# Will this change to a Trainium2 kernel pass its check?

The kernel runs 3 model parts in a row (fnetb, mingru, cerebras) on the 8 cores of one Trainium2 chip. It is written with Tile and Bass and kept as a source tree under src/, which a build step joins into one file. The check builds it, runs it in the instruction-level simulator with the race detector on, and compares the outputs with a reference. The source before the change passes.

## The change

~~~diff
--- a/src/plan.py
+++ b/src/plan.py
@@ -28,8 +28,8 @@
     rows.insert(rows.index(down[3]), lambda: core.stream.keep(DEEP))
     deep, shallow = (lambda: core.stream.keep(DEEP)), (lambda: core.stream.keep(DEPTH))
     rows += [*gates[1:3], shallow, *gates[3:], *keys(2, 4), *y, *o, *keys(4, 7), deep, *gated[:2], *early(0, 2), *keys(7, 10), *gated[2:], shallow]
-    rows += [*gated_down, *early(2, 4), deep, *early(4, 8), *keys(10, 14), shallow, *keys(14, 16), *heads[:2], ("block sent",), *heads[2:3], ("rows sent",)]
-    rows += [*heads[3:6], *later(8, 12), *heads[6:], *later(12, 16), *dense[:4]]
+    rows += [*gated_down, *early(2, 4), deep, *early(4, 8), *keys(10, 14), shallow, *keys(14, 16), *later(8, 10), ("block sent",), *heads[:2], ("rows sent",)]
+    rows += [*heads[2:6], *later(10, 12), *heads[6:], *later(12, 16), *dense[:4]]
     rows += [("mixed",), lambda: core.stream.cut_at(SHORT), *dense[4:7], ("summed",), *dense[7:9], lambda: core.stream.cut_at(RUN), *dense[9:]]
     core.stream.list(rows)
 
--- a/src/schedule.py
+++ b/src/schedule.py
@@ -126,29 +126,29 @@
     wait(c.ACT, *c.rows_sent)
     ready = turn_over(c, 2, summed, mingru.EPS, False, mem["xt0"], mingru.MLP_GAIN, keep=mem["keep"], idle=16, function=F.Silu)
     counts = gated.up(c, mem["xt0"], ready)
+    preload(c, F.Sqrt)
     c.stream.pump()
     sums.send(c, 3, blocks.product(c, 0, counts), s=0)
     c.marks["block sent"] = c.sum_sent
     c.stream.pump()
-    second = blocks.product(c, 1, counts)
-    c.keys.flip("adadada")
-    return second
-def hand_over(c, second):
+    c.keys.flip("adadadada")
+    return counts
+def hand_over(c, counts):
     summed = sums.receive(c, 3)
     rows = c.mem["rows"]
     a, d = sums.copy(c, 0, rows, [n for _, n in summed])
+    c.second = blocks.product(c, 1, counts)
     wait(c.POOL, *c.links.cast.now)
     wait(c.POOL, c.act, a)
     wait(c.POOL, c.dve, d)
     of = lambda t, r: t[64 * (r % 2) : 64 * (r % 2) + 64]
     c.marks["rows sent"] = c.pool, c.links.fan_out(c.links.rows, c.mem["row_in"][:], lambda r: of(rows[:], r))
     c.stream.pump()
-    counted = norm.stats(c, [rows[:, 0:384], rows[:, 384:768]], cerebras.EPS, True, [(c.act, a), (c.dve, d)])
-    wait(c.POOL, *counted[0])
+    counted = norm.stats(c, [rows[:, 0:384], rows[:, 384:768]], cerebras.EPS, True, [(c.act, a), (c.dve, d)], quick=True)
+    wait(c.POOL, *counted[1])
     stat = c.mem["stat"][:, 0:4]
     v = c.links.fan_out(c.links.stats, c.mem["stat_in"][:, 0:4], lambda r: of(stat, r), (c.links.rows, c.links.stats))
     x_slice, row_in = c.mem["x_slice"], c.mem["row_in"]
-    c.second_sent = c.dve, sums.send(c, 4, second)[1]
     c.sliced = c.links.swap(c.links.slices, lambda h: x_slice[64 * h : 64 * h + 64, :], lambda r: row_in[:, 192 * (r % 4) : 192 * (r % 4) + 192])
     c.holds(c.pool, *c.names("rows", "row_in", "x_slice", "stat", "stat_in"))
     c.holds(c.dve, rows)
@@ -156,10 +156,11 @@
 def attention(c, arrived):
     mem = c.mem
     c.stream.pump()
-    c.keys.flip("aaaaaaaddad")
+    c.keys.flip("adadadada")
     assert c.keys.n == BANKS
     c.stream.pump()
     normalized = intake.normalize(c, arrived)
+    c.second_sent = c.dve, sums.send(c, 4, c.second)[1]
     warm(c, 24)
     ready = intake.flip(c, normalized)
     warm(c, 6)
~~~

## Review

The diff moves the second product and the send of sum 4, replaces counted[0] with counted[1] under a new quick argument, and reorders rows in src/plan.py. What do the functions around the hunk in src/schedule.py do in order, and which waits stand around hand_over and attention?

~~~text
$ cat -n src/schedule.py | sed -n '95,174p'
95	    warm(c, 26)
96	    flipped = flip(c, mem["xt1"], [(c.dve, norm.diagonal(c, counted))], mem["keep"], mem["diag"], mingru.GAIN)
97	    c.keys.flip("dddd")
98	    ready = sums.share(c, 1, mem["xt1"], flipped)
99	    send_rows(c, 0, lambda r: mem["keep"][:])
100	    c.holds(c.dve, mem["keep"])
101	    c.holds(c.act, mem["keep"])
102	    preload(c, F.Sigmoid)
103	    gates.forget_and_feed(c, mem["xt1"], 0, ready[0])
104	    begun = sides.begin(c, mem["xt1"])
105	    gates.forget_and_feed(c, mem["xt1"], 1, ready[1])
106	    joined = carry.join(c, scan.ends(c))
107	    sided = sides.end(c, mem["xt1"], begun)
108	    carry.exchange(c, joined)
109	    c.stream.pump()
110	    c.late = Late(c.ACT, c.rank_on_act)
111	    prepared = trail.prepare(c, sided)
112	    c.keys.flip("aaaaaaaa")
113	    received = carry.receive(c)
114	    c.keys.flip("aaaaa")
115	    counts = trail.trail(c, carry.combine(c, received), prepared)
116	    c.stream.pump()
117	    product = lambda s: out.product(c, s, "go", 6, lambda f: (c.dve, counts[s, f]), "out_bias")
118	    sums.send(c, 2, product(1))
119	    preload(c, F.Sqrt)
120	    product(0)
121	def gated_part(c):
122	    mem = c.mem
123	    c.keys.flip("adada")
124	    summed = sums.receive(c, 2)
125	    c.stream.pump()
126	    wait(c.ACT, *c.rows_sent)
127	    ready = turn_over(c, 2, summed, mingru.EPS, False, mem["xt0"], mingru.MLP_GAIN, keep=mem["keep"], idle=16, function=F.Silu)
128	    counts = gated.up(c, mem["xt0"], ready)
129	    c.stream.pump()
130	    sums.send(c, 3, blocks.product(c, 0, counts), s=0)
131	    c.marks["block sent"] = c.sum_sent
132	    c.stream.pump()
133	    second = blocks.product(c, 1, counts)
134	    c.keys.flip("adadada")
135	    return second
136	def hand_over(c, second):
137	    summed = sums.receive(c, 3)
138	    rows = c.mem["rows"]
139	    a, d = sums.copy(c, 0, rows, [n for _, n in summed])
140	    wait(c.POOL, *c.links.cast.now)
141	    wait(c.POOL, c.act, a)
142	    wait(c.POOL, c.dve, d)
143	    of = lambda t, r: t[64 * (r % 2) : 64 * (r % 2) + 64]
144	    c.marks["rows sent"] = c.pool, c.links.fan_out(c.links.rows, c.mem["row_in"][:], lambda r: of(rows[:], r))
145	    c.stream.pump()
146	    counted = norm.stats(c, [rows[:, 0:384], rows[:, 384:768]], cerebras.EPS, True, [(c.act, a), (c.dve, d)])
147	    wait(c.POOL, *counted[0])
148	    stat = c.mem["stat"][:, 0:4]
149	    v = c.links.fan_out(c.links.stats, c.mem["stat_in"][:, 0:4], lambda r: of(stat, r), (c.links.rows, c.links.stats))
150	    x_slice, row_in = c.mem["x_slice"], c.mem["row_in"]
151	    c.second_sent = c.dve, sums.send(c, 4, second)[1]
152	    c.sliced = c.links.swap(c.links.slices, lambda h: x_slice[64 * h : 64 * h + 64, :], lambda r: row_in[:, 192 * (r % 4) : 192 * (r % 4) + 192])
153	    c.holds(c.pool, *c.names("rows", "row_in", "x_slice", "stat", "stat_in"))
154	    c.holds(c.dve, rows)
155	    return v
156	def attention(c, arrived):
157	    mem = c.mem
158	    c.stream.pump()
159	    c.keys.flip("aaaaaaaddad")
160	    assert c.keys.n == BANKS
161	    c.stream.pump()
162	    normalized = intake.normalize(c, arrived)
163	    warm(c, 24)
164	    ready = intake.flip(c, normalized)
165	    warm(c, 6)
166	    q, k = heads.query_and_key(c, ready)
167	    preload(c, F.Exp)
168	    multiplied = scores.multiply(c, q, k)
169	    blocks.second(c)
170	    scored = scores.cached(c, c.keys, q)
171	    new = scores.new(c, multiplied)
172	    c.stream.pump()
173	    d, a, spread = weights.rows(c, scored, new)
174	    v = heads.value(c)
~~~

Lines 146 to 152 showed stats waited through counted[0], and the old send of sum 4 before links.swap; the new one follows intake.normalize. The diff calls sums.send, sums.receive and sums.copy: which semaphores, counts and PSUM tiles do they use in src/common/sums.py?

~~~text
$ cat -n src/common/sums.py | sed -n '1,70p'
1	from src.common.tick import wait
2	def product(core, s, terms):
3	    c, counts = core, []
4	    for h in (0, 1):
5	        for i, (lhsT, rhs, ready) in enumerate(terms):
6	            if ready:
7	                wait(c.PE, *ready)
8	            ins = c.PE.matmul(c.bank[2 * s + h][:, 0:384], lhsT=lhsT, rhs=rhs(h), start=i == 0, stop=i == len(terms) - 1)
9	        counts.append(c.pe.by(ins))
10	    c.holds(c.pe, c.bank[2 * s], c.bank[2 * s + 1])
11	    return counts
12	def copy(core, s, out, counts):
13	    c = core
14	    wait(c.ACT, c.pe, counts[0])
15	    a = c.act.by(c.ACT.copy(out[:, 0:384], c.bank[2 * s][:, 0:384]))
16	    wait(c.DVE, c.pe, counts[1])
17	    d = c.dve.by(c.DVE.tensor_copy(out[:, 384:768], c.bank[2 * s + 1][:, 0:384]))
18	    c.holds(c.act, out, c.bank[2 * s])
19	    c.holds(c.dve, out, c.bank[2 * s + 1])
20	    return a, d
21	def send(core, e, counts, s=1):
22	    c, out, into = core, core.mem["send"], core.mem[f"recv{e}"]
23	    for eng in (c.ACT, c.DVE):
24	        wait(eng, *c.links.sent.now)
25	    a, d = copy(c, s, out, counts)
26	    wait(c.POOL, c.act, a)
27	    wait(c.POOL, c.dve, d)
28	    c.sum_sent = c.pool, c.links.to_pair(c.links.pair[e], c.links.sent, into[:], out[:])
29	    c.holds(c.pool, into, out)
30	    return a, d
31	def receive(core, e):
32	    c, counts, came = core, [], core.mem[f"recv{e}"]
33	    wait(c.PE, *c.links.pair[e].now)
34	    for h in (0, 1):
35	        ins = c.PE.matmul(c.bank[h][:, 0:384], lhsT=c.mem["ident"][:], rhs=came[:, 384 * h : 384 * h + 384], start=False, stop=True, skip_group_check=True)
36	        counts.append((c.pe, c.pe.by(ins)))
37	    c.holds(c.pe, came, c.mem["ident"], c.bank[0], c.bank[1])
38	    return counts
39	def share(core, e, xt, ready):
40	    c = core
41	    for tick, n in ready:
42	        wait(c.POOL, tick, n)
43	    c.links.to_pair(c.links.shared[e], c.links.lent, xt[:, 1], xt[:, 0])
44	    c.holds(c.pool, xt)
45	    return [ready, [c.links.shared[e].now]]
~~~

src/common/sums.py line 8 showed product with s=1 writing c.bank[2] and c.bank[3], line 25 copying them; lines 22 to 28 showed c.links.sent and mem["send"] shared by each send. Which lines of src/ use the banks, the stat tiles, quick, second_sent, block sent, rows sent and keys.flip?

~~~text
$ grep -rnE 'bank\[|quick|def stats|second_sent|sum_sent|"(block|rows) sent"|def preload|keys\.flip|"stat"|sums\.send|warm\(c|\.marks' src
src/schedule.py:49:    warm(c, 36)
src/schedule.py:59:    sums.send(c, 0, columns.product(c, 1, ready))
src/schedule.py:69:    sums.send(c, 1, down.product(c, 1, xt, hid[1]))
src/schedule.py:76:    counted = norm.stats(c, pieces, eps, centred, ready, keep, quick=True)
src/schedule.py:77:    warm(c, idle)
src/schedule.py:84:    warm(c, 12)
src/schedule.py:90:    c.keys.flip("a")
src/schedule.py:91:    kept = finish.rows(c, norm.stats(c, norm.halves(c), fnetb.EPS, True, summed, quick=True))
src/schedule.py:92:    c.keys.flip("aaaaaa")
src/schedule.py:94:    c.keys.flip("a")
src/schedule.py:95:    warm(c, 26)
src/schedule.py:97:    c.keys.flip("dddd")
src/schedule.py:112:    c.keys.flip("aaaaaaaa")
src/schedule.py:114:    c.keys.flip("aaaaa")
src/schedule.py:118:    sums.send(c, 2, product(1))
src/schedule.py:123:    c.keys.flip("adada")
src/schedule.py:130:    sums.send(c, 3, blocks.product(c, 0, counts), s=0)
src/schedule.py:131:    c.marks["block sent"] = c.sum_sent
src/schedule.py:134:    c.keys.flip("adadada")
src/schedule.py:144:    c.marks["rows sent"] = c.pool, c.links.fan_out(c.links.rows, c.mem["row_in"][:], lambda r: of(rows[:], r))
src/schedule.py:148:    stat = c.mem["stat"][:, 0:4]
src/schedule.py:151:    c.second_sent = c.dve, sums.send(c, 4, second)[1]
src/schedule.py:153:    c.holds(c.pool, *c.names("rows", "row_in", "x_slice", "stat", "stat_in"))
src/schedule.py:159:    c.keys.flip("aaaaaaaddad")
src/schedule.py:163:    warm(c, 24)
src/schedule.py:165:    warm(c, 6)
src/schedule.py:187:    warm(c, 90)
src/schedule.py:190:    warm(c, 12)
src/schedule.py:193:    warm(c, 30)
src/common/sums.py:8:            ins = c.PE.matmul(c.bank[2 * s + h][:, 0:384], lhsT=lhsT, rhs=rhs(h), start=i == 0, stop=i == len(terms) - 1)
src/common/sums.py:10:    c.holds(c.pe, c.bank[2 * s], c.bank[2 * s + 1])
src/common/sums.py:15:    a = c.act.by(c.ACT.copy(out[:, 0:384], c.bank[2 * s][:, 0:384]))
src/common/sums.py:17:    d = c.dve.by(c.DVE.tensor_copy(out[:, 384:768], c.bank[2 * s + 1][:, 0:384]))
src/common/sums.py:18:    c.holds(c.act, out, c.bank[2 * s])
src/common/sums.py:19:    c.holds(c.dve, out, c.bank[2 * s + 1])
src/common/sums.py:28:    c.sum_sent = c.pool, c.links.to_pair(c.links.pair[e], c.links.sent, into[:], out[:])
src/common/sums.py:35:        ins = c.PE.matmul(c.bank[h][:, 0:384], lhsT=c.mem["ident"][:], rhs=came[:, 384 * h : 384 * h + 384], start=False, stop=True, skip_group_check=True)
src/common/sums.py:37:    c.holds(c.pe, came, c.mem["ident"], c.bank[0], c.bank[1])
src/common/flip.py:16:            ins = c.PE.matmul(c.bank[h][:, 128 * i : 128 * i + 128], lhsT=rows[:, 128 * j : 128 * j + 128], rhs=by[:], start=True, stop=True)
src/common/flip.py:23:            piece, gains = c.bank[0][:].rearrange("p (j t) -> p j t", j=4), c.columns.span(gain, 0, 4)
(164 lines in all)
~~~

That list, cut at 40 of 164 lines, showed quick=True at src/schedule.py 76 and 91 and no reader of second_sent or definition of stats. Which file defines stats, normalize and product of blocks, and who reads second_sent and the marks?

~~~text
$ grep -rnE 'def (stats|normalize|second|product|flip|swap|fan_out|to_pair|warm|preload|wait|receive|query_and_key|apply)\(|second_sent|(core|c)\.marks|c\.sliced|core\.sliced|Sqrt|\["stat"\]' src
src/schedule.py:62:    preload(c, F.Sqrt)
src/schedule.py:70:    preload(c, F.Sqrt)
src/schedule.py:119:    preload(c, F.Sqrt)
src/schedule.py:131:    c.marks["block sent"] = c.sum_sent
src/schedule.py:144:    c.marks["rows sent"] = c.pool, c.links.fan_out(c.links.rows, c.mem["row_in"][:], lambda r: of(rows[:], r))
src/schedule.py:148:    stat = c.mem["stat"][:, 0:4]
src/schedule.py:151:    c.second_sent = c.dve, sums.send(c, 4, second)[1]
src/schedule.py:152:    c.sliced = c.links.swap(c.links.slices, lambda h: x_slice[64 * h : 64 * h + 64, :], lambda r: row_in[:, 192 * (r % 4) : 192 * (r % 4) + 192])
src/schedule.py:178:    preload(c, F.Sqrt)
src/common/sums.py:2:def product(core, s, terms):
src/common/sums.py:31:def receive(core, e):
src/common/flip.py:11:def flip(core, xt, ready, rows, by, gain, bias=None):
src/common/norm.py:6:IDENTITY, SQRT = mybir.ActivationFunctionType.Identity, mybir.ActivationFunctionType.Sqrt
src/common/norm.py:9:def stats(core, pieces, eps, centred, ready=(), keep=None, of="", quick=False):
src/common/norm.py:62:    c, st, diag = core, core.mem["stat"], core.mem["diag"]
src/common/stream.py:55:            if row[0] in c.marks:
src/common/stream.py:56:                wait(c.SP, *c.marks[row[0]])
src/common/stream.py:57:            return row[0] in c.marks
src/common/tick.py:15:def wait(eng, tick, value):
src/common/exchange.py:29:    def to_pair(self, arrived, read, theirs, mine):
src/common/exchange.py:68:    def fan_out(self, arrived, theirs, mine, await_=()):
src/common/exchange.py:76:    def swap(self, arrived, theirs, mine):
src/common/ready.py:2:def warm(core, n):
src/common/ready.py:12:def preload(core, function):
src/fnetb/down.py:2:def product(core, s, xt, ready):
src/fnetb/columns.py:2:def product(core, s, ready):
src/fnetb/finish.py:7:    c, st, V, counts = core, core.mem["stat"], core.DVE, []
src/fnetb/finish.py:20:    c, mem, st = core, core.mem, core.mem["stat"]
src/mingru/blocks.py:11:def product(core, b, counts):
src/mingru/blocks.py:23:def second(core):
src/mingru/blocks.py:26:    wait(c.DVE, *c.second_sent)
src/mingru/out.py:2:def product(core, s, name, chunks, ready, bias=None):
src/mingru/carry.py:30:def receive(core):
src/cerebras/mix.py:19:    c.marks["mixed"] = c.pe, c.pe.by(ins)
src/cerebras/intake.py:5:def normalize(core, arrived):
src/cerebras/intake.py:13:def flip(core, counts):
src/cerebras/widen.py:6:def normalize(core):
src/cerebras/widen.py:18:        c.holds(tick, x, rows, mem["stat"])
src/cerebras/widen.py:20:def flip(core, ready):
src/cerebras/heads.py:10:def query_and_key(core, ready):
(43 lines in all)
~~~

Lines 131 and 144 of src/schedule.py set the marks block sent and rows sent, which the diff also moves in src/plan.py. Which lines of src/ use quick, second_sent, block sent, rows sent, BANKS or stat_in, and where do the plan's rows stand?

~~~text
$ grep -rnE 'quick|second_sent|block sent|rows sent|rows_sent|bank_of|BANKS|stat_in' src
src/schedule.py:4:from src.cerebras.keys import BANKS, Keys
src/schedule.py:38:    c.rows_sent = (c.pool, v)
src/schedule.py:76:    counted = norm.stats(c, pieces, eps, centred, ready, keep, quick=True)
src/schedule.py:91:    kept = finish.rows(c, norm.stats(c, norm.halves(c), fnetb.EPS, True, summed, quick=True))
src/schedule.py:126:    wait(c.ACT, *c.rows_sent)
src/schedule.py:131:    c.marks["block sent"] = c.sum_sent
src/schedule.py:144:    c.marks["rows sent"] = c.pool, c.links.fan_out(c.links.rows, c.mem["row_in"][:], lambda r: of(rows[:], r))
src/schedule.py:149:    v = c.links.fan_out(c.links.stats, c.mem["stat_in"][:, 0:4], lambda r: of(stat, r), (c.links.rows, c.links.stats))
src/schedule.py:151:    c.second_sent = c.dve, sums.send(c, 4, second)[1]
src/schedule.py:153:    c.holds(c.pool, *c.names("rows", "row_in", "x_slice", "stat", "stat_in"))
src/schedule.py:160:    assert c.keys.n == BANKS
src/common/norm.py:9:def stats(core, pieces, eps, centred, ready=(), keep=None, of="", quick=False):
src/common/norm.py:25:    return aggregate(c, raw[:], eps, centred, of, quick)
src/common/norm.py:26:def aggregate(core, raw, eps, centred, of="", quick=False):
src/common/norm.py:33:    if quick:
src/common/norm.py:34:        return quick_root(c, v, eps, centred, of)
src/common/norm.py:41:def quick_root(core, v, eps, centred, of=""):
src/fnetb/finish.py:31:    return norm.quick_root(c, v, eps, False)
src/plan.py:31:    rows += [*gated_down, *early(2, 4), deep, *early(4, 8), *keys(10, 14), shallow, *keys(14, 16), *heads[:2], ("block sent",), *heads[2:3], ("rows sent",)]
src/mingru/blocks.py:26:    wait(c.DVE, *c.second_sent)
src/cerebras/widen.py:10:    ready = norm.aggregate(c, x[:, :, 96:102], EPS, True, quick=True)
src/cerebras/plan.py:6:    "row_in": ("act", 16896, (64, 768), BF), "rows_in": ("act", 23040, (64, 768), BF), "stat_in": ("act", 39584, (64, 8), F32),
src/cerebras/scores.py:3:from src.cerebras.keys import BANKS
src/cerebras/scores.py:7:    assert keys.n == BANKS
src/cerebras/keys.py:3:BANKS = 48
~~~

The grep showed stats with quick at src/common/norm.py line 9 and quick_root at line 41, and blocks.second waiting on second_sent. What do counted[0] and counted[1] hold with and without quick, which engines write which columns of stat, and does either return order all four columns for the POOL read at src/schedule.py line 149?

~~~text
$ cat -n src/common/norm.py | sed -n '5,72p'
5	A = mybir.AluOpType
6	IDENTITY, SQRT = mybir.ActivationFunctionType.Identity, mybir.ActivationFunctionType.Sqrt
7	def halves(core):
8	    return [core.bank[h][:, 0:384] for h in (0, 1)]
9	def stats(core, pieces, eps, centred, ready=(), keep=None, of="", quick=False):
10	    c, raw = core, core.mem["raw" + of]
11	    for i in (0, 1):
12	        if ready:
13	            wait(c.DVE, *ready[i])
14	        if keep is not None:
15	            if i:
16	                wait(c.DVE, c.act, a)
17	            wait(c.ACT, *((c.dve, v) if i else ready[1]))
18	            a = c.act.by(c.ACT.copy(keep[:, 384 * (1 - i) : 384 * (1 - i) + 384], pieces[1 - i]))
19	        v = c.dve.by(c.DVE.bn_stats(raw[:, 6 * i : 6 * i + 6], pieces[i]))
20	    if keep is not None:
21	        c.holds(c.act, keep)
22	        c.kept = a
23	    wait(c.DVE, c.dve, v)
24	    c.holds(c.dve, raw)
25	    return aggregate(c, raw[:], eps, centred, of, quick)
26	def aggregate(core, raw, eps, centred, of="", quick=False):
27	    c, st = core, core.mem["stat" + of]
28	    v = c.dve.by(c.DVE.bn_aggr(st[:, 0:2], raw))
29	    wait(c.DVE, c.dve, v)
30	    if not centred:
31	        v = c.dve.by(c.DVE.scalar_tensor_tensor(st[:, 1:2], st[:, 0:1], st[:, 0:1], st[:, 1:2], op0=A.mult, op1=A.add))
32	        wait(c.DVE, c.dve, v)
33	    if quick:
34	        return quick_root(c, v, eps, centred, of)
35	    v = rsqrt(c, st[:, 1:2], eps, st)
36	    if centred:
37	        wait(c.DVE, c.dve, v)
38	        v = c.dve.by(c.DVE.tensor_scalar(st[:, 3:4], st[:, 0:1], st[:, 2:3], -1.0, op0=A.mult, op1=A.mult))
39	    c.holds(c.dve, st)
40	    return (c.dve, v), (c.dve, v)
41	def quick_root(core, v, eps, centred, of=""):
42	    c, st, i = core, core.mem["stat" + of], EPS.index(eps)
43	    wait(c.ACT, c.dve, v)
44	    a = c.act.by(c.ACT.activation(st[:, 4:5], st[:, 1:2], SQRT, bias=c.mem["eps"][:, i : i + 1], scale=1.0))
45	    wait(c.DVE, c.act, a)
46	    v = n = c.dve.by(c.DVE.reciprocal(st[:, 2:3], st[:, 4:5]))
47	    if centred:
48	        wait(c.DVE, c.dve, v)
49	        n = c.dve.by(c.DVE.tensor_scalar(st[:, 3:4], st[:, 0:1], st[:, 2:3], -1.0, op0=A.mult, op1=A.mult))
50	    c.holds(c.dve, st)
51	    c.holds(c.act, st, c.mem["eps"])
52	    return (c.dve, v), (c.dve, n)
53	def on_dve(core, out, piece, centred, of=""):
54	    c, st = core, core.mem["stat" + of]
55	    if centred:
56	        return c.dve.by(c.DVE.tensor_scalar(out, piece, st[:, 0:1], st[:, 2:3], op0=A.subtract, op1=A.mult))
57	    return c.dve.by(c.DVE.tensor_scalar(out, piece, st[:, 2:3], None, op0=A.mult))
58	def on_act(core, out, piece, centred, of=""):
59	    c, st = core, core.mem["stat" + of]
60	    return c.act.by(c.ACT.activation(out, piece, IDENTITY, bias=st[:, 3:4] if centred else 0.0, scale=st[:, 2:3]))
61	def diagonal(core, ready):
62	    c, st, diag = core, core.mem["stat"], core.mem["diag"]
63	    wait(c.DVE, *ready[0])
64	    v = c.dve.by(c.DVE.tensor_scalar(diag[:], c.mem["ident"][:], st[:, 2:3], None, op0=A.mult))
65	    c.holds(c.dve, st, diag, c.mem["ident"])
66	    return v
67	def scale(core, pieces, centred, ready, of=""):
68	    c, st, rows, n = core, core.mem["stat" + of], core.mem["rows" + of], pieces[0].shape[1]
69	    wait(c.ACT, *ready[1])
70	    wait(c.DVE, *ready[0])
71	    wait(c.DVE, c.act, c.kept)
72	    a = on_act(c, rows[:, n:768], pieces[1], centred, of)
~~~

The grep showed normalize at src/cerebras/intake.py line 5 and flip at line 13, between which the new send of sum 4 stands. Which engines, waits, banks and tiles do they use, and is anything of mem["send"] or banks 2 and 3 touched there?

~~~text
$ cat -n src/cerebras/intake.py | sed -n '1,45p'
1	from src.common import norm
2	from src.common.flip import gained
3	from src.common.tick import wait
4	from src.cerebras.config import BIAS, GAIN
5	def normalize(core, arrived):
6	    c, x = core, core.mem["row_in"]
7	    for eng in (c.DVE, c.ACT):
8	        wait(eng, c.pool, arrived)
9	    counts = norm.scale(c, [x[:, 0:512], x[:, 512:768]], True, [(c.pool, arrived)] * 2, of="_in")
10	    c.holds(c.dve, x)
11	    c.holds(c.act, x)
12	    return counts
13	def flip(core, counts):
14	    c, mem, ready = core, core.mem, {}
15	    wait(c.PE, c.dve, counts[0])
16	    wait(c.PE, c.act, counts[1])
17	    flipped = []
18	    for h in (0, 1):
19	        for i in range(3):
20	            at = 128 * (3 * h + i)
21	            ins = c.PE.matmul(c.bank[h][:, 64 * i : 64 * i + 64], lhsT=mem["rows_in"][:, at : at + 128], rhs=mem["ident"][0:64, 0:64], start=True, stop=True)
22	        flipped.append(c.pe.by(ins))
23	    for h, eng, tick in ((0, c.DVE, c.dve), (1, c.ACT, c.act)):
24	        wait(eng, c.pe, flipped[h])
25	        for i in range(3):
26	            for j in (3 * h + i, 6 + 3 * h + i):
27	                ins = gained(c, h, mem["h_t"][:, j, :], c.bank[h][:, 64 * i : 64 * i + 64], c.columns.col(GAIN, j), c.columns.col(BIAS, j))
28	                ready[j] = (tick, tick.by(ins))
29	        c.holds(tick, mem["h_t"], c.bank[h], mem["cols"])
30	    c.holds(c.pe, *c.names("rows_in", "ident"), c.bank[0], c.bank[1])
31	    return {j: ready[j] for i in range(3) for j in (i, 6 + i, 3 + i, 9 + i)}
~~~

counted[1] closes stat, whereas with quick counted[0] stops at column 2: src/common/norm.py lines 46 to 52 give counted[1] after columns 2 and 3. Intake flip uses banks 0 and 1, waiting on normalize counts that now precede the copy of banks 2 and 3. Which banks does heads.query_and_key (src/cerebras/heads.py line 10) write, and after which waits?

~~~text
$ cat -n src/cerebras/heads.py | sed -n '1,50p'
1	from concourse import mybir
2	from src.common import ring
3	from src.common.ready import nudge
4	from src.common.tick import wait
5	from src.cerebras.config import K_BIAS, Q_BIAS
6	A = mybir.AluOpType
7	IDENTITY = mybir.ActivationFunctionType.Identity
8	def of_head(ap, i):
9	    return ap.rearrange("p (b h) -> p h b", h=3)[:, i]
10	def query_and_key(core, ready):
11	    c, mem, counts, order = core, core.mem, {}, list(ready)
12	    for bank, n in ((2, "q"), (3, "k")):
13	        w = c.stream.use(*(f"c{n}{k}" for k in range(3)))
14	        for i in range(3):
15	            for k in order:
16	                wait(c.PE, *ready[k])
17	                lhsT, first, last = w[k // 4][:, k % 4, 128 * i : 128 * i + 128], k == order[0], k == order[-1]
18	                ins = c.PE.matmul(c.bank[bank][:, 64 * i : 64 * i + 64], lhsT=lhsT, rhs=mem["h_t"][:, k, :], start=first, stop=last)
19	                if bank + i == 2 and not last:
20	                    nudge(c)
21	        counts[n] = c.pe.by(ins)
22	        c.stream.free(*(f"c{n}{k}" for k in range(3)))
23	    wait(c.ACT, c.pe, counts["q"])
24	    wait(c.DVE, c.pe, counts["k"])
25	    for i in range(3):
26	        at = slice(64 * i, 64 * i + 64)
27	        a = c.ACT.activation(of_head(mem["q_t"][:], i), c.bank[2][:, at], IDENTITY, bias=c.columns.col(Q_BIAS, i), scale=1.0)
28	        d = c.DVE.tensor_scalar(of_head(mem["k_t"][:], i), c.bank[3][:, at], c.columns.col(K_BIAS, i), None, op0=A.add)
29	    c.act.by(a)
30	    c.dve.by(d)
31	    c.holds(c.pe, mem["h_t"], c.bank[2], c.bank[3])
32	    c.holds(c.act, mem["q_t"], mem["cols"], c.bank[2])
33	    c.holds(c.dve, mem["k_t"], mem["cols"], c.bank[3])
34	    return c.act.n, c.dve.n
35	def value(core):
36	    c, mem, out = core, core.mem, ring.take(core, 4)[0:64, 0:384]
37	    w = c.stream.use(*(f"cv{k}" for k in range(3)))
38	    wait(c.PE, *c.last.now)
39	    c.PE.matmul(out, lhsT=mem["ones"][:, 0:64], rhs=mem["v_bias"][:], start=True, stop=False)
40	    for k in range(12):
41	        ins = c.PE.matmul(out, lhsT=mem["h_t"][:, k, :], rhs=w[k // 4][:, k % 4, :], start=False, stop=k == 11)
42	    v = c.pe.by(ins)
43	    c.stream.free(*(f"cv{k}" for k in range(3)))
44	    wait(c.ACT, c.pe, v)
45	    c.act.by(c.ACT.copy(mem["new_v"][:], out))
46	    ring.done(c, 4, c.act)
47	    c.holds(c.pe, *c.names("h_t", "ones", "v_bias"), c.bank[4])
48	    c.holds(c.act, mem["new_v"])
49	    return c.act.n
~~~

Lines 12 to 18 open bank 2 with k = order[0] = 0 after ready[0], a DVE count by intake lines 23 to 31, whereas src/common/sums.py line 15 reads bank 2 on ACT. stream.use also stands before that matmul. Can a load of the q weights be ordered after that ACT copy (src/common/stream.py)?

~~~text
$ cat -n src/common/stream.py | sed -n '1,80p'
1	from src.common.arena import REGION
2	from src.common.tick import Tick, wait, waits
3	UNIT, UNITS, DEPTH, DEEP = 1536, REGION["ring"][1] // 1536, 6, 9
4	RUN, SHORT = 1536, 512
5	PART = 2048
6	def cut(out, source, most):
7	    shape = out.shape
8	    n, d = (1, shape[1]) if len(shape) == 2 else shape[1:]
9	    run = most if 2 * d > most else None
10	    if len(shape) == 2:
11	        k = -(-2 * d // PART)
12	        return [(out[:, i * d // k : (i + 1) * d // k], source[:, i * d // k : (i + 1) * d // k], run) for i in range(k)]
13	    if run:
14	        return [(out[:, i, :], source[:, i, :], run) for i in range(n)]
15	    step = -(-n // -(-2 * n * d // PART))
16	    return [(out[:, i : min(i + step, n), :], source[:, i : min(i + step, n), :], None) for i in range(0, n, step)]
17	class Load:
18	    def __init__(self, name, source, shape, units, at):
19	        self.name, self.source, self.shape, self.units, self.at = name, source, shape, units, at
20	        self.tensor, self.landed, self.freed = None, [], None
21	class Stream:
22	    def __init__(self, core):
23	        self.core, self.ticks = core, [Tick(core.tc, f"load{i}") for i in range(DEEP)]
24	        self.rows, self.loads, self.by_name, self.next, self.head, self.issued = [], [], {}, 0, 0, 0
25	        self.flown, self.run, self.depth = [], RUN, DEPTH
26	        self.placed = {}
27	    def list(self, rows):
28	        for row in rows:
29	            if callable(row) or len(row) != 4:
30	                self.rows.append(row)
31	                continue
32	            name, source, shape, units = row
33	            if self.head % UNITS + units > UNITS:
34	                self.head += UNITS - self.head % UNITS
35	            load = Load(name, source, shape, units, self.head)
36	            self.head += units
37	            self.rows.append(load)
38	            self.loads.append(load)
39	            self.by_name[name] = load
40	    def cut_at(self, run):
41	        self.run = run
42	    def keep(self, depth):
43	        self.depth = depth
44	    def pump(self):
45	        while self.next < len(self.rows) and self.write(self.rows[self.next]):
46	            self.next += 1
47	    def write(self, row):
48	        c = self.core
49	        if isinstance(row, Load):
50	            return self.ring_load(row)
51	        if callable(row):
52	            row()
53	            return True
54	        if len(row) == 1:
55	            if row[0] in c.marks:
56	                wait(c.SP, *c.marks[row[0]])
57	            return row[0] in c.marks
58	        if row[4] not in c.free:
59	            return False
60	        self.placed[row[0]] = self.fly(row[3], row[1], row[2], c.free[row[4]])
61	        return True
62	    def fly(self, out, source, tensor, free):
63	        c, raised = self.core, []
64	        for to, piece, run in cut(out, source, self.run):
65	            tick = self.ticks[len(self.flown) % DEEP]
66	            if len(self.flown) >= self.depth:
67	                wait(c.SP, *self.flown[-self.depth])
68	            waits(c.SP, free)
69	            self.flown.append((tick, tick.by(c.SP.dma_start(out=to, in_=piece, max_dma_last_dim=run), 16)))
70	            raised.append(self.flown[-1])
71	            c.holds(tick, tensor)
72	        return raised
73	    def ring_load(self, load):
74	        c, i = self.core, self.issued
75	        over = [x for x in self.loads[:i] if x.at < load.at + load.units - UNITS and x.at + x.units > load.at - UNITS]
76	        if any(x.freed is None for x in over):
77	            return False
78	        load.tensor = c.mem.place(load.name, "ring", load.at % UNITS * UNIT, load.shape)
79	        load.landed = self.fly(load.tensor[:], load.source, load.tensor, [(c.pe, max(x.freed for x in over))] if over else [])
80	        self.issued += 1
~~~

The grep put warm and preload in src/common/ready.py, lines 2 and 12; both warm calls stand between the copy and query_and_key. What do they write on PE and ACT, and do they or nudge wait on ACT?

~~~text
$ cat -n src/common/ready.py | sed -n '1,40p'
1	from src.common import ring
2	def warm(core, n):
3	    ident, out = core.mem["ident"][:], ring.take(core, 4 + core.keys.n % 4)[:].rearrange("p (f n) -> p f n", f=4)
4	    for _ in range(n // 4):
5	        core.PE.matmul(out, lhsT=ident, rhs=ident.unsqueeze(1).broadcast_to([128, 4, 128]), start=True, stop=True)
6	def nudge(core):
7	    ident = core.mem["ident"][:]
8	    core.PE.matmul(ring.take(core, 7)[:, 0:128], lhsT=ident, rhs=ident, start=True, stop=True)
9	def spare(core):
10	    core.dve.by(core.DVE.memset(core.mem["spare"][:], 0.0))
11	    core.holds(core.dve, core.mem["spare"])
12	def preload(core, function):
13	    c, spare = core, core.mem["spare"]
14	    c.act.by(c.ACT.activation(spare[:, 1:2], spare[:, 0:1], function))
15	    c.holds(c.act, spare)
~~~

Intake flip calls gained from src/common/flip.py between the ACT copy and the first q product. Does gained on DVE carry any wait on ACT that would order the ready[0] count after the ACT copy of bank 2?

~~~text
$ cat -n src/common/flip.py | sed -n '1,40p'
1	from concourse import mybir
2	from src.common.tick import wait, waits
3	A = mybir.AluOpType
4	IDENTITY = mybir.ActivationFunctionType.Identity
5	def gained(core, act, out, piece, gain, bias):
6	    if act:
7	        return core.ACT.activation(out, piece, IDENTITY, bias=bias if bias is not None else 0.0, scale=gain)
8	    if bias is None:
9	        return core.DVE.tensor_scalar(out, piece, gain, None, op0=A.mult)
10	    return core.DVE.tensor_scalar(out, piece, gain, bias, op0=A.mult, op1=A.add)
11	def flip(core, xt, ready, rows, by, gain, bias=None):
12	    c, split, flipped = core, 3 if bias else 4, []
13	    waits(c.PE, ready)
14	    for h, chunks in ((0, range(split)), (1, range(split, 6))):
15	        for i, j in enumerate(chunks):
16	            ins = c.PE.matmul(c.bank[h][:, 128 * i : 128 * i + 128], lhsT=rows[:, 128 * j : 128 * j + 128], rhs=by[:], start=True, stop=True)
17	        flipped.append(c.pe.by(ins))
18	    c.holds(c.pe, rows, by)
19	    for h, eng, tick in ((0, c.DVE, c.dve), (1, c.ACT, c.act)):
20	        wait(eng, c.pe, flipped[h])
21	        wait(eng, *c.links.lent.now)
22	        if not (h or bias):
23	            piece, gains = c.bank[0][:].rearrange("p (j t) -> p j t", j=4), c.columns.span(gain, 0, 4)
24	            ins = c.DVE.tensor_tensor(xt[:, 0, 0:4, :], piece, gains.unsqueeze(2).broadcast_to([128, 4, 128]), op=A.mult)
25	        else:
26	            for i, j in enumerate(range(split, 6) if h else range(split)):
27	                ins = gained(c, h, xt[:, 0, j, :], c.bank[h][:, 128 * i : 128 * i + 128], c.columns.col(gain, j), c.columns.col(bias, j) if bias else None)
28	        tick.by(ins)
29	        c.holds(tick, xt, c.bank[h], c.mem["cols"])
30	    return [c.dve.now, c.act.now]
~~~

src/common/flip.py lines 5 to 10 and ready.py lines 2 to 8 carry no ACT wait of their own, but both warm and nudge call ring.take; stream lines 62 to 79 make loads wait on depth, free and PE ticks. Where is ring.take defined, and what frees the rows later moved ahead of heads?

~~~text
$ grep -rnE 'def (take|done|wait|waits|use|later|early|col)\(|wait\((c|core)\.PE, \*?(core|c)\.(ring|last|banks|act|held)|\.free\b.*=|free\[|(later|early|heads) = |core\.banks|\.wait_ge' src
src/common/core.py:22:        self.free = {}
src/common/stream.py:60:        self.placed[row[0]] = self.fly(row[3], row[1], row[2], c.free[row[4]])
src/common/stream.py:82:    def use(self, *names):
src/common/tick.py:15:def wait(eng, tick, value):
src/common/tick.py:17:        eng.wait_ge(tick.sem, value - tick.base)
src/common/tick.py:19:def waits(eng, pairs):
src/common/columns.py:37:    def col(self, name, i):
src/common/ring.py:2:def take(core, i):
src/common/ring.py:5:def done(core, i, tick):
src/common/exchange.py:58:                    c.POOL.wait_ge(self.read.sem, after[rank])
src/common/exchange.py:74:                G.wait_ge(tick.sem, 8)
src/common/exchange.py:78:        return self.arms(send, lambda rank: self.core.POOL.wait_ge(arrived.sem, 32))
src/common/exchange.py:82:        return self.arms(send, lambda rank: G.wait_ge(arrived.sem, 96) if rank == 0 else None)
src/common/exchange.py:89:        self.arms(send, lambda rank: c.POOL.wait_ge(self.hello.sem, 16))
src/fnetb/tokens.py:30:    c.free["values, first half"] = [c.pe.now]
src/plan.py:18:    early = lambda a, b: cerebras.values(ins, values, a, b, "values, first half")
src/plan.py:19:    later = lambda a, b: cerebras.values(ins, values, a, b, "values, second half")
src/mingru/trail.py:23:    c.free["values, second half"] = [c.dve.now]
src/mingru/carry.py:33:    c.ACT.wait_ge(c.links.ends.sem, c.late.count)
src/mingru/carry.py:35:    wait(c.PE, c.act, c.act.by(c.ACT.copy(mem["picked"][:], steps)))
src/cerebras/mix.py:5:    wait(c.PE, c.act, valued)
src/cerebras/intake.py:16:    wait(c.PE, c.act, counts[1])
src/cerebras/dense.py:22:    wait(c.PE, c.act, ready)
src/cerebras/dense.py:55:    wait(c.PE, *c.last.now)
src/cerebras/weights.py:37:    wait(c.PE, c.act, a)
src/cerebras/scores.py:8:    wait(c.PE, c.act, q)
src/cerebras/heads.py:38:    wait(c.PE, *c.last.now)
~~~

The matches showed c.free for the later rows set at src/mingru/trail.py line 23 from c.dve.now, before the moved rows are due; they did not show the body of ring.take. The intake counts and the first q product leave the ACT read of bank 2 without a wait on PE in the lines read. Does the check report that as a race?

## Verdict

1. The change delays the second product until after sums.copy and its send (sum 4) until after intake.normalize, uses quick stats, and reorders loads.
2. stat: src/common/norm.py 46-52 return counted[1] after columns 2 and 3, in DVE order. Closed.
3. Banks 0 and 1: product with s=1 writes banks 2 and 3 (src/common/sums.py 8). Closed.
4. Loads: later rows get their free entry at src/mingru/trail.py 23, called before gated_part; both marks are set before the pump of src/schedule.py 145. No block seen.
5. Bank 2, the heaviest risk: sums.py 15 reads it on ACT, line 17 reads bank 3 on DVE. Before, both copies preceded normalize on their engines, and intake.py 15-16 made PE wait for both normalize counts, so PE followed both reads. Now the copies follow normalize, and those counts cover neither.
6. heads.py 12-18 opens bank 2 with k = 0 after ready[0]. By intake.py 23-31 chunks 0 and 6 are DVE's, 3 and 9 ACT's. DVE order covers bank 3, but the first start=True write to bank 2 awaits no ACT count taken after the copy. The ACT wait for chunk 3 comes two products later, too late.
7. gained has no wait; stream loads wait on marks, earlier loads and PE or free counts. Open: bodies of ring.take and stream.use, likely older counts, and POOL's swap before to_pair, in exchange.py, whose bodies were unread. Data race weighs most.

Forecast: data race.

## The check

~~~text
tile_stack_fnetb_mingru_cerebras.py: 52 modules, 1790 lines
E   concourse.bass_interp.WorkerRaceCondition: Worker process crashed during simulation: 1 (exit code 1), 2 (exit code 1), 3 (exit code 1), 5 (exit code 1), 6 (exit code 1), 7 (exit code 1)
E   Worker 1 raised bass_rust.PsumBankConflict: PSUM bank conflict (core 0): PE WRITE(bank2) and the earlier Activation READ(bank2) both use PSUM bank 2, partitions 0-31, and nothing orders them: the earlier instruction is Activation instruction #142 and engine PE is only synchronized with Activation instructions through #141. Two engines may not access one 2048-byte PSUM bank within the same 32-partition quadrant at the same time, reads included and whether or not their bytes overlap (here partitions 0-127 on Activation and 0-127 on PE): the bank is one single-ported RAM per partition and the hardware does not arbitrate. On trn2 the NEFF runs to completion and NRT reports TRAINIUM_NC_ERROR_TYPE_PSUM_COLLISION (NRT_EXEC_COMPLETED_WITH_ERR, code 1004), a colliding read can return corrupted data and a colliding Activation or DVE write is mostly dropped; measured for every pairing of a PE write, an Activation read or write and a DVE read or write in one block, clean across quadrants and across banks. Order the two with a semaphore wait, or put them on different banks. (neuron-cc's sched
E   Prior Instruction I-6610 : ACT TensorCopy wait:S[sent]>=64 out=[dt.bfloat16@timed_kernel/send_105_set:[[768, 128], [1, 384]]] in=[dt.float32@bank2_set:[[512, 128], [1, 384]]]  update:S[act]++1 layer=timed_kernel
E   Current Instruction I-6910 :  PE Matmult wait:S[dve]>=139 out=[dt.float32@bank2_set:[[512, 128], [1, 64]]] in=[dt.bfloat16@timed_kernel/h_t_160_set:[[768, 128], [1, 64]], dt.bfloat16@timed_kernel/cq0_4885_set:[[1536, 128], [1, 128]]] start_tensor_calc=True stop_tensor_calc=False tile_size=(128, 128) tile_position=(0, 0)  layer=timed_kernel
E   Prior READ AP: PhysicalAccessPattern(ap=[[512, 128], [1, 384]], offset=0, dtype=dt.float32, dynamic_ap_info=None, memref='bank2', memsetref='bank2_set', shape_register=None, bass_ap=None)
E   Current WRITE AP: PhysicalAccessPattern(ap=[[512, 128], [1, 64]], offset=0, dtype=dt.float32, dynamic_ap_info=None, memref='bank2', memsetref='bank2_set', shape_register=None, bass_ap=None)
E   Prior Instruction Traceback:
E     File "test_sim_stack_fnetb_mingru_cerebras.py", line 1161, in test_tile_stack_fnetb_mingru_cerebras
E       _rtest()
E     File "test_sim_stack_fnetb_mingru_cerebras.py", line 867, in test_tile_stack_fnetb_mingru_cerebras
E       _ret = tile_stack_fnetb_mingru_cerebras_kernel(tc, ins, outs)
E     File "src/main.py:17, in tile_stack_fnetb_mingru_cerebras_kernel
E       schedule__run(tc, ins, outs)
E     File "src/schedule.py:25, in schedule__run
E       schedule__attention(c, schedule__hand_over(c, schedule__gated_part(c)))
E     File "src/schedule.py:163, in schedule__attention
E       c.second_sent = c.dve, common_sums__send(c, 4, c.second)[1]
E     File "src/common/sums.py:25, in common_sums__send
E       a, d = common_sums__copy(c, s, out, counts)
E     File "src/common/sums.py:15, in common_sums__copy
E       a = c.act.by(c.ACT.copy(out[:, 0:384], c.bank[2 * s][:, 0:384]))
E   Current Instruction Traceback:
E     File "test_sim_stack_fnetb_mingru_cerebras.py", line 1161, in test_tile_stack_fnetb_mingru_cerebras
E       _rtest()
E     File "test_sim_stack_fnetb_mingru_cerebras.py", line 867, in test_tile_stack_fnetb_mingru_cerebras
E       _ret = tile_stack_fnetb_mingru_cerebras_kernel(tc, ins, outs)
E     File "src/main.py:17, in tile_stack_fnetb_mingru_cerebras_kernel
E       schedule__run(tc, ins, outs)
E     File "src/schedule.py:25, in schedule__run
E       schedule__attention(c, schedule__hand_over(c, schedule__gated_part(c)))
E     File "src/schedule.py:167, in schedule__attention
E       q, k = cerebras_heads__query_and_key(c, ready)
E     File "src/cerebras/heads.py:18, in cerebras_heads__query_and_key
E       ins = c.PE.matmul(c.bank[bank][:, 64 * i : 64 * i + 64], lhsT=lhsT, rhs=mem["h_t"][:, k, :], start=first, stop=last)
E   (The other workers' errors are in this exception's `raised`, and on stderr.)
1 failed
~~~

## Finding the cause

The check reports a PSUM bank conflict: the PE write of bank 2 at src/cerebras/heads.py line 18 is ordered only through ACT instruction 141, whereas the copy is 142. What do the changed lines of src/schedule.py look like around the send of sum 4, and where can PE be made to wait for that copy?

~~~text
$ cat -n src/schedule.py | sed -n '121,180p'
121	def gated_part(c):
122	    mem = c.mem
123	    c.keys.flip("adada")
124	    summed = sums.receive(c, 2)
125	    c.stream.pump()
126	    wait(c.ACT, *c.rows_sent)
127	    ready = turn_over(c, 2, summed, mingru.EPS, False, mem["xt0"], mingru.MLP_GAIN, keep=mem["keep"], idle=16, function=F.Silu)
128	    counts = gated.up(c, mem["xt0"], ready)
129	    preload(c, F.Sqrt)
130	    c.stream.pump()
131	    sums.send(c, 3, blocks.product(c, 0, counts), s=0)
132	    c.marks["block sent"] = c.sum_sent
133	    c.stream.pump()
134	    c.keys.flip("adadadada")
135	    return counts
136	def hand_over(c, counts):
137	    summed = sums.receive(c, 3)
138	    rows = c.mem["rows"]
139	    a, d = sums.copy(c, 0, rows, [n for _, n in summed])
140	    c.second = blocks.product(c, 1, counts)
141	    wait(c.POOL, *c.links.cast.now)
142	    wait(c.POOL, c.act, a)
143	    wait(c.POOL, c.dve, d)
144	    of = lambda t, r: t[64 * (r % 2) : 64 * (r % 2) + 64]
145	    c.marks["rows sent"] = c.pool, c.links.fan_out(c.links.rows, c.mem["row_in"][:], lambda r: of(rows[:], r))
146	    c.stream.pump()
147	    counted = norm.stats(c, [rows[:, 0:384], rows[:, 384:768]], cerebras.EPS, True, [(c.act, a), (c.dve, d)], quick=True)
148	    wait(c.POOL, *counted[1])
149	    stat = c.mem["stat"][:, 0:4]
150	    v = c.links.fan_out(c.links.stats, c.mem["stat_in"][:, 0:4], lambda r: of(stat, r), (c.links.rows, c.links.stats))
151	    x_slice, row_in = c.mem["x_slice"], c.mem["row_in"]
152	    c.sliced = c.links.swap(c.links.slices, lambda h: x_slice[64 * h : 64 * h + 64, :], lambda r: row_in[:, 192 * (r % 4) : 192 * (r % 4) + 192])
153	    c.holds(c.pool, *c.names("rows", "row_in", "x_slice", "stat", "stat_in"))
154	    c.holds(c.dve, rows)
155	    return v
156	def attention(c, arrived):
157	    mem = c.mem
158	    c.stream.pump()
159	    c.keys.flip("adadadada")
160	    assert c.keys.n == BANKS
161	    c.stream.pump()
162	    normalized = intake.normalize(c, arrived)
163	    c.second_sent = c.dve, sums.send(c, 4, c.second)[1]
164	    warm(c, 24)
165	    ready = intake.flip(c, normalized)
166	    warm(c, 6)
167	    q, k = heads.query_and_key(c, ready)
168	    preload(c, F.Exp)
169	    multiplied = scores.multiply(c, q, k)
170	    blocks.second(c)
171	    scored = scores.cached(c, c.keys, q)
172	    new = scores.new(c, multiplied)
173	    c.stream.pump()
174	    d, a, spread = weights.rows(c, scored, new)
175	    v = heads.value(c)
176	    ready = weights.columns(c, d, a)
177	    mix.new(c, spread, v)
178	    mixed = mix.cached(c, ready)
179	    preload(c, F.Sqrt)
180	    mix.exchange(c, mixed)
~~~

blocks.second is the reader of second_sent at src/mingru/blocks.py line 26, and sums.send also returns the ACT count. Does second use bank 2 or 3 or the mem["send"] tile in a way that needs the ACT count as well as the DVE count?

~~~text
$ cat -n src/mingru/blocks.py | sed -n '1,50p'
1	from concourse import bass, mybir
2	from src.common import sums
3	from src.common.tick import wait
4	ADD = mybir.AluOpType.add
5	def mark_own(core):
6	    c, own, ident = core, core.mem["own"], core.mem["ident"]
7	    v = c.dve.by(c.DVE.memset(own[:], 0.0))
8	    wait(c.DVE, c.dve, v)
9	    c.dve.by(c.DVE.tensor_copy(own[:].rearrange("p b t -> p (b t)")[:, bass.ds(c.slots[0][0], 128)], ident[:]))
10	    c.holds(c.dve, own, ident)
11	def product(core, b, counts):
12	    c, mem = core, core.mem
13	    w, terms = c.stream.use(*(f"md{k}" for k in range(4))), []
14	    for f in range(8):
15	        rhs = lambda h, f=f: w[f // 2][:, f % 2, 384 * h : 384 * h + 384]
16	        terms.append((mem["hidden"][:, f, 128 * b : 128 * b + 128], rhs, (c.dve, counts[f // 2, 1])))
17	    terms.append((mem["own"][:, b, :], lambda h: mem["keep"][:, 384 * h : 384 * h + 384], c.owned))
18	    done = sums.product(c, b, terms)
19	    c.holds(c.pe, *c.names("hidden", "own", "keep"))
20	    if b:
21	        c.stream.free(*(f"md{k}" for k in range(4)))
22	    return done
23	def second(core):
24	    c, mem = core, core.mem
25	    wait(c.DVE, *c.links.pair[4].now)
26	    wait(c.DVE, *c.second_sent)
27	    c.dve.by(c.DVE.tensor_tensor(mem["keep"][:], mem["send"][:], mem["recv4"][:], op=ADD))
28	    c.holds(c.dve, *c.names("keep", "send", "recv4"))
~~~

Item 7 of the verdict left open the order on POOL of swap before to_pair, defined in src/common/exchange.py at lines 76 and 29. What does each wait for on POOL?

~~~text
$ cat -n src/common/exchange.py | sed -n '25,84p'
25	        self.hello = tick("hello")
26	        self.root = [tick(f"root{i}") for i in range(3)]
27	        self.reads = dict.fromkeys(range(8), 0)
28	        self.waited = dict.fromkeys(range(8), 0)
29	    def to_pair(self, arrived, read, theirs, mine):
30	        c = self.core
31	        for arm in c.POOL.switch_core_id(n=ARMS):
32	            c.POOL.remote_dma(theirs, mine, arrived.sem, read.sem, **route(arm, arm.logical % 8 ^ 1))
33	        arrived.arrives(16)
34	        read.arrives(16)
35	        return c.pool.by(c.POOL.nop())
36	    def gather(self, arrived, theirs, mine, settle=True, pattern="R p f -> S p R f"):
37	        c, G = self.core, self.core.POOL
38	        G.remote_dma_broadcast_einops(theirs, mine, arrived.sem, self.cast.sem, repeat=pattern)
39	        self.cast.arrives(G.remote_dma_broadcast_local_sem_inc)
40	        arrived.arrives(16)
41	        if settle:
42	            wait(G, *self.cast.now)
43	        c.pool.by(G.nop())
44	    def deal(self, arrived, theirs, mine):
45	        c, G = self.core, self.core.POOL
46	        G.remote_dma_broadcast_einops(theirs, mine, arrived.sem, self.cast.sem, rearrange="R p (S f) -> S p R f")
47	        self.cast.arrives(G.remote_dma_broadcast_local_sem_inc)
48	        arrived.arrives(16)
49	        wait(G, *self.cast.now)
50	        c.pool.by(G.nop())
51	    def arms(self, send, landed=None):
52	        c, after = self.core, dict(self.reads)
53	        for arm in c.POOL.switch_core_id(n=ARMS):
54	            rank = arm.logical % 8
55	            after[rank] = self.reads[rank] + send(arm, rank)
56	            if landed:
57	                if after[rank] > self.waited[rank]:
58	                    c.POOL.wait_ge(self.read.sem, after[rank])
59	                landed(rank)
60	        self.reads = after
61	        if landed:
62	            self.waited = dict(after)
63	        return c.pool.by(c.POOL.nop())
64	    def transfer(self, arm, rank, arrived, theirs, mine, by=route):
65	        to = by(arm, rank)
66	        self.core.POOL.remote_dma(theirs, mine, arrived.sem, self.read.sem, **to)
67	        return engines(to)
68	    def fan_out(self, arrived, theirs, mine, await_=()):
69	        G, transfer = self.core.POOL, self.transfer
70	        def send(arm, rank):
71	            return sum(transfer(arm, r, arrived, theirs, mine(r), share_out) for r in range(rank, 8, 2)) if rank < 2 else 0
72	        def landed(rank):
73	            for tick in await_:
74	                G.wait_ge(tick.sem, 8)
75	        return self.arms(send, landed if await_ else None)
76	    def swap(self, arrived, theirs, mine):
77	        send = lambda arm, rank: sum(self.transfer(arm, r, arrived, theirs(rank % 2), mine(r)) for r in (rank, rank ^ 1))
78	        return self.arms(send, lambda rank: self.core.POOL.wait_ge(arrived.sem, 32))
79	    def to_root(self, i, theirs, mine):
80	        G, arrived = self.core.POOL, self.root[i]
81	        send = lambda arm, rank: self.transfer(arm, 0, arrived, theirs(rank), mine(rank))
82	        return self.arms(send, lambda rank: G.wait_ge(arrived.sem, 96) if rank == 0 else None)
83	    def greet(self, after):
84	        c, t = self.core, self.core.mem["hello"]
~~~

Item 7 of the verdict also left ring.take open, whose file is src/common/ring.py with take at line 2. Which counts does it make PE wait for?

~~~text
$ cat -n src/common/ring.py | sed -n '1,12p'
1	from src.common.tick import waits
2	def take(core, i):
3	    waits(core.PE, core.evacuated[i])
4	    return core.bank[i]
5	def done(core, i, tick):
6	    core.evacuated[i] = [tick.now]
7	    core.holds(tick, core.bank[i])
~~~

ring.take waits on older evacuation counts; swap makes POOL wait for the read semaphore and for its arrivals (src/common/exchange.py lines 57, 58 and 78), and blocks.second reads all of mem["send"]. The second product now reads hidden and keep later. Where do hidden, send, rows, keep and row_in lie, and do any of these ranges overlap?

~~~text
$ grep -rnE '"(hidden|keep|own|send|recv[0-9]|rows|row_in|rows_in|stat_in|x_slice|h_t|xt0|xt1|stat|ring)": ?\(|REGION' src
src/common/arena.py:3:REGION = {"const": (0, 7168), "keys": (7168, 49152), "values": (56320, 49152), "ring": (105472, 67584), "act": (173056, 39744)}
src/common/arena.py:12:        start, size = REGION[region]
src/common/stream.py:1:from src.common.arena import REGION
src/common/stream.py:3:UNIT, UNITS, DEPTH, DEEP = 1536, REGION["ring"][1] // 1536, 6, 9
src/common/shared.py:3:    "xt0": ("act", 0, (128, 2, 6, 128), BF), "xt1": ("act", 3072, (128, 2, 6, 128), BF), "hidden": ("act", 6144, (128, 12, 256), BF),
src/common/shared.py:4:    "send": ("act", 12288, (128, 768), BF), "rows": ("act", 13824, (128, 768), BF), "keep": ("act", 15360, (128, 768), BF),
src/common/shared.py:6:    "stat": ("act", 39424, (128, 8), F32), "raw": ("act", 39456, (128, 12), F32), "spare": ("act", 39520, (128, 8), F32),
src/common/shared.py:7:    "recv4": ("act", 19968, (128, 768), BF), "own": ("act", 38528, (128, 2, 128), BF),
src/cerebras/plan.py:6:    "row_in": ("act", 16896, (64, 768), BF), "rows_in": ("act", 23040, (64, 768), BF), "stat_in": ("act", 39584, (64, 8), F32),
src/cerebras/plan.py:8:    "all_x": ("act", 18432, (128, 8, 102), F32), "x_sent": ("act", 29600, (128, 102), F32), "h_t": ("act", 3072, (128, 12, 64), BF), "q_t": ("act", 4608, (128, 192), BF),
src/cerebras/plan.py:13:    "x_slice": ("act", 30752, (128, 192), BF), "peak": ("act", 31136, (64, 16), F32), "y_own": ("act", 31200, (128, 192), BF),
~~~

The lines read so far show one failing worker message for bank 2; the list of crashed workers is longer. Do the other workers name another hazard than bank 2 in check.log?

~~~text
$ grep -rnE 'raised|Conflict|RaceCondition|SemaphoreRace|deadlock|Prior Instruction I|Current Instruction I' check.log
353:E   concourse.bass_interp.WorkerRaceCondition: Worker process crashed during simulation: 1 (exit code 1), 2 (exit code 1), 3 (exit code 1), 5 (exit code 1), 6 (exit code 1), 7 (exit code 1)
354:E   Worker 1 raised bass_rust.PsumBankConflict: PSUM bank conflict (core 0): PE WRITE(bank2) and the earlier Activation READ(bank2) both use PSUM bank 2, partitions 0-31, and nothing orders them: the earlier instruction is Activation instruction #142 and engine PE is only synchronized with Activation instructions t
356:E   Prior Instruction I-6610 : ACT TensorCopy wait:S[sent]>=64 out=[dt.bfloat16@timed_kernel/send_105_set:[[768, 128], [1, 384]]] in=[dt.float32@bank2_set:[[512, 128], [1, 384]]]  update:S[act]++1 layer=timed_kernel
357:E   Current Instruction I-6910 :  PE Matmult wait:S[dve]>=139 out=[dt.float32@bank2_set:[[512, 128], [1, 64]]] in=[dt.bfloat16@timed_kernel/h_t_160_set:[[768, 128], [1, 64]], dt.bfloat16@timed_kernel/cq0_4885_set:[[1536, 128], [1, 128]]] start_tensor_calc=True stop_tensor_calc=False tile_size=(128, 128) tile_positi
392:E   (The other workers' errors are in this exception's `raised`, and on stderr.)
~~~

The addresses printed show hidden at 6144, send at 12288, rows at 13824, keep at 15360 and row_in at 16896; a tile of (128, 768) BF takes 1536 bytes in each partition, so keep ends where row_in begins. Workers 1, 2, 3, 5, 6 and 7 (cores 0, 1, 2, 4, 5 and 6) crashed; check.log names the conflict on bank 2 for core 0 alone. Does a PE wait for the ACT count of the copy cure the check?

The message names the PE write of bank 2 at src/cerebras/heads.py line 18 against the ACT read at src/common/sums.py line 15: PE is ordered after ACT instruction 141, the copy is 142. The changed line 163 of src/schedule.py sends sum 4 after intake.normalize. intake.flip waits on PE for the normalize counts, which by the message reach ACT instruction 141, so it no longer covers the copy. The q product then waits for ready[0], a DVE count (the message prints dve 139), because chunks 0 and 6 are gained on DVE; the first ACT chunk is third in order. Its first start=True matmul thus overwrites bank 2 with no wait on the copy. Bank 3 is copied on DVE before those chunks, so ready[0] covers it.

~~~diff
--- a/src/schedule.py
+++ b/src/schedule.py
@@ -160,10 +160,12 @@
     assert c.keys.n == BANKS
     c.stream.pump()
     normalized = intake.normalize(c, arrived)
-    c.second_sent = c.dve, sums.send(c, 4, c.second)[1]
+    a, d = sums.send(c, 4, c.second)
+    c.second_sent = c.dve, d
     warm(c, 24)
     ready = intake.flip(c, normalized)
     warm(c, 6)
+    wait(c.PE, c.act, a)
     q, k = heads.query_and_key(c, ready)
     preload(c, F.Exp)
     multiplied = scores.multiply(c, q, k)
~~~

The check likely passes: PE waits for the ACT count of the bank 2 copy before the first q product. ACT reaches that copy before its own intake chunks, so no cycle arises, and the late send, the quick stats and the load order stay.

~~~text
tile_stack_fnetb_mingru_cerebras.py: 52 modules, 1792 lines
Relative error of output 0 in the simulator: 3.646e-03
Relative error of output 1 in the simulator: 6.559e-03
Relative error of output 2 in the simulator: 7.588e-03
1 passed
~~~

The fix was run again with one part left out at a time (lines of the changed kernel):
- src/schedule.py:163: needed; without it: E   UnboundLocalError: cannot access local variable 'a' where it is not associated with a value
- src/schedule.py:167: needed; without it: E   concourse.bass_interp.WorkerRaceCondition: Worker process crashed during simulation: 1 (exit code 1), 2 (exit code 1), 3 (exit code 1), 4 (exit code 1)

## Why

In src/schedule.py the change moved the send of sum 4 behind intake.normalize. Its ACT copy of bank 2 (src/common/sums.py line 15) then came after the normalize counts that PE awaits in src/cerebras/intake.py lines 15 and 16. The first q product (src/cerebras/heads.py line 18) waited for ready[0], a DVE count, and so wrote bank 2 unordered with that copy: the check named ACT instruction 142, with PE synchronized through 141. With a PE wait for the copy's ACT count before query_and_key the check passed; without it WorkerRaceCondition returned, its printed line naming no bank.

In these runs PE's first q write to bank 2 held where PE had awaited an ACT count taken at or after the copy, and failed where its latest awaited ACT count preceded it.

Read before the verdict: src/schedule.py:95-174, src/common/sums.py:1-70, src/common/norm.py:5-72, src/cerebras/intake.py:1-45, src/cerebras/heads.py:1-50, src/common/stream.py:1-80, src/common/ready.py:1-40, src/common/flip.py:1-40.
